# Will this change to a Trainium2 kernel pass its check?

The kernel runs 4 model parts in a row (lintf, samvit, mingru, tinystar) on the 8 cores of one Trainium2 chip. It is written with Tile and Bass and kept as a source tree under src/, which a build step joins into one file. The check builds it, runs it in the instruction-level simulator with the race detector on, and compares the outputs with a reference. The source before the change passes.

## The change

~~~diff
--- a/src/common/stream.py
+++ b/src/common/stream.py
@@ -1,7 +1,7 @@
 from src.common.isa import F32
 from src.common.lanes import Mark
 RING = 32
-IN_FLIGHT = 1_100_000
+IN_FLIGHT = 4_000_000
 LARGE = 60_000
 class Batch:
     def __init__(self, name, loads, queue="sync"):
@@ -16,8 +16,6 @@
         self.count, self.live, self.done, self.flying = [0] * RING, {}, [], []
     def add(self, batches):
         self.order += batches
-    def add_first(self, batches):
-        self.order[:0] = batches
     def through(self, name, after=None):
         self.hold(after)
         while True:
--- a/src/lintf/loads.py
+++ b/src/lintf/loads.py
@@ -17,7 +17,7 @@
     up, down = tiled(i("w_mup")), i("w_mdown").rearrange("(k p) n -> p k n", p=128)
     ups = [Batch(f"l.up{k}", [(t("l.up")[:, k, :], up[:, k, :])]) for k in range(4)]
     vec = wide_loads([i(n) for n in C.WIDE_M], t("l.wide_m")) + tall_loads([i("b_mup")], t("l.tall"))
-    out += [ups[0], Batch("l.vec", vec), Batch("l.rows2", rows[3:]), *ups[1:]]
+    out += [Batch("l.vec", vec), Batch("l.rows2", rows[3:]), *ups]
     out += [Batch(f"l.down{c}", pieces(t("l.down"), down, 8 * c, 8 * c + 8, 4)) for c in range(2)]
     return out
 
--- a/src/lintf/mix.py
+++ b/src/lintf/mix.py
@@ -46,11 +46,10 @@
     b = p.act.after(high).copy(t("l.mT")[:, 2:4, :], src(3))
     p.bank[2].free, p.bank[3].free = a, b
     return [a, b]
-def stage(p, k, states, idle):
+def stage(p, k, states):
     q = queries(p, k)
     residual(p)
-    idle(p)
-    spin(p, 4, 3)
+    spin(p, 4, 5)
     state = summed(p, states)
     mT = ratio(p, q, state)
     return chain(p, p.bank[RESIDUAL].ap, rows_by(p.t("l.mT"), p.t("l.wo"), ALL), [mT, p.stream.mark("l.wo")], part="next")
--- a/src/mingru/windows.py
+++ b/src/mingru/windows.py
@@ -12,9 +12,9 @@
 def stage(p, halves):
     t, fold, src = p.t, p.t("m.fold"), p.t("s.halves")
     low, twin, high = p.bank[0], p.bank[1], p.bank[2]
-    a = chain(p, low.ap[:N, :], [(fold, src[:, 0:512])], halves)
-    b = chain(p, twin.ap[:N, :], [(fold, src[:, 0:512])])
-    c = chain(p, high.ap[:N, 0:256], [(fold, src[:, 512:768])])
+    a = chain(p, low.ap[:N, :], [(fold, src[:, 0:512])], [halves, low.free])
+    b = chain(p, twin.ap[:N, :], [(fold, src[:, 0:512])], twin.free)
+    c = chain(p, high.ap[:N, 0:256], [(fold, src[:, 512:768])], high.free)
     y = p.dve.after(a).tensor_copy(t("m.y1")[:, 0:512], low.ap[:N, :])
     total, root = t("m.total")[:, 0:1], t("m.total")[:, 1:2]
     s = p.act.after(b).activation(t("m.junk"), twin.ap[:N, :], FN.Square, accum_out=total)
--- a/src/schedule.py
+++ b/src/schedule.py
@@ -29,14 +29,12 @@
     first, second = s_loads.batches(p, core)
     m_own, m_late = m_loads.batches(p)
     vec, kn, vn, t_first, t_late = t_loads.batches(p, core)
-    p.stream.add_first(first[:2] + m_own[:1] + [vec])
-    for batches in (first[2:], second, m_own[1:], [kn], m_late, t_first, [vn], t_late):
+    for batches in (first, second, m_own[:1], [vec], m_own[1:], [kn], m_late, t_first, [vn], t_late):
         p.stream.add(batches)
 def ahead(p):
-    s_attend.ahead(p)
     m_scan.ahead(p)
     t_query.ahead(p)
-    p.dve.after(p.stream.mark("t.vec")).tensor_scalar(p.t("t.eighth"), p.t("t.rows")[0:2, :], 0.125, None, ALU.mult)
+    p.dve.tensor_scalar(p.t("t.eighth"), p.t("t.rows")[0:2, :], 0.125, None, ALU.mult)
 def run(tc, ins, outs):
     with ExitStack() as stack, tc.manual_schedule():
         p = Program(tc, ins, outs, PLAN, stack)
@@ -45,20 +43,20 @@
         side = nc.vector.snap(nc.vector.partition_id() // 4)
         p.gathered = slots.gathered(p)
         with p.section("lintf"):
-            p.stream.through("l.up0")
+            p.stream.through("l.rows2")
             core = nc.sync.partition_id()
             fill(p, core)
-            p.stream.through("t.vec")
             consts.make(p)
             nc.gpsimd.remote_dma_hostgen_rebase()
             k, mine = l_attend.stage(p)
             states = exchange.gather(p, "states", t("l.states"), t("l.mine").rearrange("p j f -> p (j f)"), mine)
-            p.stream.through("l.down1", after=states.here)
-            y = l_mlp.stage(p, l_mix.stage(p, k, states, ahead))
+            p.stream.through("s.rows", after=states.here)
+            y = l_mlp.stage(p, l_mix.stage(p, k, states))
             warm.spin(p, 0, 10)
             rows = exchange.swap(p, "rows", t("l.pair")[:, 0, :], t("l.pair")[:, 1, :], y)
             p.stream.through("s.far", after=rows.here)
         with p.section("samvit"):
+            s_attend.ahead(p)
             s_attend.prepare(p)
             qk, v = s_attend.stage(p, side)
             m_windows.prepare(p)
@@ -71,6 +69,7 @@
             p.stream.through("m.gate", after=halves.here)
         with p.section("mingru"):
             p.act.engine.preload_act_table(FN.Silu)
+            ahead(p)
             piece, y1 = m_windows.stage(p, None)
             pieces = exchange.gather(p, "pieces", t("m.pieces"), t("m.piece").rearrange("p k r -> p (k r)"), piece)
             p.stream.through("m.up", after=pieces.here)
~~~

## Review

The change touches the load stream, the l.up order, the place of ahead, and waits in src/mingru/windows.py. How does src/common/stream.py issue loads, count semaphores and bound the bytes in flight?

~~~text
$ cat -n src/common/stream.py | sed -n '1,80p'
1	from src.common.isa import F32
2	from src.common.lanes import Mark
3	RING = 32
4	IN_FLIGHT = 1_100_000
5	LARGE = 60_000
6	class Batch:
7	    def __init__(self, name, loads, queue="sync"):
8	        self.name, self.loads, self.queue = name, loads, queue
9	class Stream:
10	    def __init__(self, program):
11	        self.nc = program.nc
12	        self.ring = [program.tc.alloc_semaphore(f"load{i}") for i in range(RING)]
13	        self.order, self.issued = [], 0
14	        self.begin()
15	    def begin(self):
16	        self.count, self.live, self.done, self.flying = [0] * RING, {}, [], []
17	    def add(self, batches):
18	        self.order += batches
19	    def add_first(self, batches):
20	        self.order[:0] = batches
21	    def through(self, name, after=None):
22	        self.hold(after)
23	        while True:
24	            batch = self.order.pop(0)
25	            self.issue(batch)
26	            if batch.name == name:
27	                return
28	    def hold(self, mark):
29	        if mark is not None:
30	            self.nc.sync.wait_ge(mark.sem, mark.count)
31	    def issue(self, batch):
32	        large = size_of(batch.loads[0][0]) >= LARGE
33	        groups = [[load] for load in batch.loads] if large else [batch.loads]
34	        self.live[batch.name] = [self.load(group, getattr(self.nc, batch.queue)) for group in groups]
35	    def load(self, loads, engine):
36	        slot = self.issued % RING
37	        self.issued += 1
38	        if self.count[slot]:
39	            engine.wait_ge(self.ring[slot], self.count[slot])
40	        self.count[slot] += 16 * len(loads)
41	        mark = Mark(self.ring[slot], self.count[slot])
42	        if engine is self.nc.sync:
43	            self.make_room(sum(size_of(dst) for dst, _ in loads), mark)
44	        for dst, src in loads:
45	            engine.dma_start(out=dst, in_=src).then_inc(self.ring[slot], 16)
46	        self.done += [(mark, dst) for dst, _ in loads]
47	        return mark
48	    def make_room(self, size, mark):
49	        while self.flying and sum(n for n, _ in self.flying) + size > IN_FLIGHT:
50	            _, oldest = self.flying.pop(0)
51	            self.nc.sync.wait_ge(oldest.sem, oldest.count)
52	        self.flying.append((size, mark))
53	    def mark(self, *names):
54	        return [self.live.get(n) for n in names]
55	    def finish(self, done):
56	        for mark, ap in self.done:
57	            t = ap.tensor
58	            done.setdefault((mark.sem, mark.count), []).append(t[tuple(slice(None) for _ in t.shape)])
59	def size_of(ap):
60	    n = 4 if ap.dtype == F32 else 2
61	    for k in ap.shape:
62	        n *= k
63	    return n
~~~

The stream issues batches in list order, waits the ring slot before reuse at line 39, and bounds bytes only for nc.sync at line 42. begin resets the counts and live. Possible hazards: mark returning None for an unissued batch, bank reuse. In which order does src/schedule.py run the sections and loads?

~~~text
$ cat -n src/schedule.py | sed -n '1,80p'
1	from contextlib import ExitStack
2	from src.common import consts, exchange, outputs, slots, warm
3	from src.common.isa import ALU, FN
4	from src.common.program import Program
5	from src.lintf import attend as l_attend
6	from src.lintf import loads as l_loads
7	from src.lintf import mix as l_mix
8	from src.lintf import mlp as l_mlp
9	from src.lintf import plan as l_plan
10	from src.mingru import loads as m_loads
11	from src.mingru import mlp as m_mlp
12	from src.mingru import plan as m_plan
13	from src.mingru import scan as m_scan
14	from src.mingru import windows as m_windows
15	from src.samvit import attend as s_attend
16	from src.samvit import loads as s_loads
17	from src.samvit import mlp as s_mlp
18	from src.samvit import plan as s_plan
19	from src.samvit import scores as s_scores
20	from src.tinystar import attend as t_attend
21	from src.tinystar import keys as t_keys
22	from src.tinystar import loads as t_loads
23	from src.tinystar import mlp as t_mlp
24	from src.tinystar import plan as t_plan
25	from src.tinystar import query as t_query
26	from src.tinystar import total as t_total
27	PLAN = [*consts.PLAN, *slots.PLAN, *l_plan.PLAN, *s_plan.PLAN, *m_plan.PLAN, *t_plan.PLAN]
28	def fill(p, core):
29	    first, second = s_loads.batches(p, core)
30	    m_own, m_late = m_loads.batches(p)
31	    vec, kn, vn, t_first, t_late = t_loads.batches(p, core)
32	    p.stream.add_first(first[:2] + m_own[:1] + [vec])
33	    for batches in (first[2:], second, m_own[1:], [kn], m_late, t_first, [vn], t_late):
34	        p.stream.add(batches)
35	def ahead(p):
36	    s_attend.ahead(p)
37	    m_scan.ahead(p)
38	    t_query.ahead(p)
39	    p.dve.after(p.stream.mark("t.vec")).tensor_scalar(p.t("t.eighth"), p.t("t.rows")[0:2, :], 0.125, None, ALU.mult)
40	def run(tc, ins, outs):
41	    with ExitStack() as stack, tc.manual_schedule():
42	        p = Program(tc, ins, outs, PLAN, stack)
43	        t, nc = p.t, p.nc
44	        p.stream.add(l_loads.batches(p))
45	        side = nc.vector.snap(nc.vector.partition_id() // 4)
46	        p.gathered = slots.gathered(p)
47	        with p.section("lintf"):
48	            p.stream.through("l.up0")
49	            core = nc.sync.partition_id()
50	            fill(p, core)
51	            p.stream.through("t.vec")
52	            consts.make(p)
53	            nc.gpsimd.remote_dma_hostgen_rebase()
54	            k, mine = l_attend.stage(p)
55	            states = exchange.gather(p, "states", t("l.states"), t("l.mine").rearrange("p j f -> p (j f)"), mine)
56	            p.stream.through("l.down1", after=states.here)
57	            y = l_mlp.stage(p, l_mix.stage(p, k, states, ahead))
58	            warm.spin(p, 0, 10)
59	            rows = exchange.swap(p, "rows", t("l.pair")[:, 0, :], t("l.pair")[:, 1, :], y)
60	            p.stream.through("s.far", after=rows.here)
61	        with p.section("samvit"):
62	            s_attend.prepare(p)
63	            qk, v = s_attend.stage(p, side)
64	            m_windows.prepare(p)
65	            mT = s_scores.stage(p, qk, v)
66	            heads = exchange.swap(p, "heads", t("s.other"), t("s.mT").rearrange("p j r -> p (j r)"), mT)
67	            p.stream.through("s.down1", after=heads.here)
68	            s_mlp.early(p, mT)
69	            part = s_mlp.stage(p, heads)
70	            halves = exchange.scatter(p, "halves", t("s.halves"), t("s.part"), part, "R (m S j) c -> S (R m j) c", m=4, j=4)
71	            p.stream.through("m.gate", after=halves.here)
72	        with p.section("mingru"):
73	            p.act.engine.preload_act_table(FN.Silu)
74	            piece, y1 = m_windows.stage(p, None)
75	            pieces = exchange.gather(p, "pieces", t("m.pieces"), t("m.piece").rearrange("p k r -> p (k r)"), piece)
76	            p.stream.through("m.up", after=pieces.here)
77	            t_keys.turn(p, range(0, 12), (4, 5, 6, 7), t_keys.double(p))
78	            warm.spin(p, 1, 7)
79	            g = m_scan.stage(p, pieces)
80	            trail = exchange.scatter(p, "trail", t("m.gT"), t("m.g"), g)
~~~

The lintf part stops at l.up0, then at t.vec, then at l.down1 (lines 48 to 56); the diff stops at l.rows2 and then at s.rows. s_attend.ahead moves from the lintf section to the start of samvit, and the rest of ahead to the mingru section, after the stop at m.gate. What batches does src/samvit/loads.py hold, and which of them are first and second?

~~~text
$ cat -n src/samvit/loads.py | sed -n '1,25p'
1	from concourse import bass
2	from src.common.stream import Batch
3	from src.common.vectors import pieces, tall_loads, tiled, wide_loads
4	from src.samvit import config as C
5	def batches(p, core):
6	    i, t = (lambda n: p.ins["samvit_" + n]), p.t
7	    w = lambda name, src: Batch("s." + name, list(zip((t("s." + name)[:, 0:4, :], t("s." + name)[:, 4:6, :]), tiled(i(src), joined=True))))
8	    half = core // 4
9	    halves = i("w_o").rearrange("(a k p) n -> a p k n", a=2, p=128)
10	    pick = lambda a: halves[bass.ds(a, 1), :, :, :].rearrange("a p k n -> (a p) k n")
11	    up, down = tiled(i("w_up")), i("w_down").rearrange("(k p) n -> p k n", p=128)
12	    first = [
13	        Batch("s.vec", wide_loads([i(n) for n in C.WIDE], t("s.wide")) + tall_loads([i(n) for n in C.TALL], t("s.tall"))),
14	        Batch("s.rows", wide_loads([i(n) for n in C.ROWS], t("s.rows"))),
15	        Batch("s.hank", [(t("s.hank"), bass.AP(i("pos_bias").tensor, 384, [[1, 128], [1023, 6], [1, 128]]))]),
16	        w("wq", "w_q"),
17	        w("wk", "w_k"),
18	        w("wv", "w_v"),
19	        Batch("s.own", [(t("s.own"), pick(half))]),
20	        Batch("s.far", [(t("s.far"), pick(1 - half))]),
21	        *[Batch(f"s.up{c}", pieces(t("s.up"), up, 2 * c, 2 * c + 2, 1)) for c in range(3)],
22	    ]
23	    return first, [
24	        *[Batch(f"s.down{c}", pieces(t("s.down"), down, 6 * c, 6 * c + 6, 2)) for c in range(2)],
25	    ]
~~~

How does src/common/program.py open a section and end it?

~~~text
$ cat -n src/common/program.py | sed -n '1,50p'
1	from contextlib import contextmanager
2	from src.common.arena import Arena
3	from src.common.lanes import EPOCH, Lane
4	from src.common.stream import Stream
5	class Bank:
6	    def __init__(self, ap):
7	        self.ap, self.free = ap, None
8	class Program:
9	    def __init__(self, tc, ins, outs, plan, stack):
10	        self.tc, self.nc = tc, tc.nc
11	        nc = tc.nc
12	        self.ins = {k: v[tuple(slice(None) for _ in v.shape)] for k, v in ins.items()}
13	        self.outs = [v[:, :] for v in outs]
14	        engines = dict(pe=nc.tensor, act=nc.scalar, dve=nc.vector, pool=nc.gpsimd)
15	        self.lanes = {k: Lane(k, e, tc.alloc_semaphore("lane_" + k)) for k, e in engines.items()}
16	        self.pe, self.act, self.dve, self.pool = (self.lanes[k] for k in engines)
17	        self.arena = Arena(tc, plan, stack)
18	        self.pairs = self.arena.pairs
19	        self.bank = [Bank(self.pairs[i // 2][:, i % 2, :]) for i in range(8)]
20	        self.stream = Stream(self)
21	        self.entered = False
22	    def t(self, name):
23	        return self.arena.ap(name)
24	    @contextmanager
25	    def section(self, name):
26	        done = {}
27	        EPOCH[0] += 1
28	        with self.tc.tile_critical(name=name, done=done):
29	            for lane in self.lanes.values():
30	                lane.begin()
31	            for bank in self.bank:
32	                bank.free = None
33	            self.stream.begin()
34	            self.finished, self.foreign = {}, []
35	            yield
36	            self.stream.finish(done)
37	            for sem, count, ap in self.foreign:
38	                done.setdefault((sem, count), []).append(whole(ap))
39	            for lane in self.lanes.values():
40	                assert lane.covered, f"{name}: the last instructions of {lane.name} raise nothing"
41	                if lane.count:
42	                    late = [whole(a) for n, a in lane.touched.items() if n not in self.finished]
43	                    done.setdefault((lane.sem, lane.count), []).extend(late)
44	            for tensor, mark in self.finished.values():
45	                done.setdefault((mark.sem, mark.count), []).append(tensor)
46	    def finish(self, ap, mark):
47	        self.finished[ap.tensor.name] = (whole(ap), mark)
48	def whole(ap):
49	    t = ap.tensor
50	    return t[tuple(slice(None) for _ in t.shape)]
~~~

How does src/common/lanes.py wait and mark, and what does after do with None or with a list of marks?

~~~text
$ cat -n src/common/lanes.py | sed -n '1,38p'
1	EPOCH = [0]
2	class Mark:
3	    def __init__(self, sem, count):
4	        self.sem, self.count, self.epoch = sem, count, EPOCH[0]
5	class Quiet:
6	    def __init__(self, lane):
7	        self.lane = lane
8	    def __getattr__(self, op):
9	        return lambda *args, **how: self.lane.issue(op, False, args, how)
10	class Lane:
11	    def __init__(self, name, engine, sem):
12	        self.name, self.engine, self.sem = name, engine, sem
13	        self.quiet = Quiet(self)
14	        self.begin()
15	    def begin(self):
16	        self.count, self.covered, self.seen, self.touched = 0, True, {}, {}
17	    def after(self, *marks):
18	        for m in marks:
19	            if isinstance(m, (list, tuple)):
20	                self.after(*m)
21	            elif m is not None and m.epoch == EPOCH[0] and self.seen.get(id(m.sem), 0) < m.count:
22	                self.engine.wait_ge(m.sem, m.count)
23	                self.seen[id(m.sem)] = m.count
24	        return self
25	    def issue(self, op, marked, args, how):
26	        for a in (*args, *how.values()):
27	            tensor = getattr(a, "tensor", None)
28	            if tensor is not None and tensor.name not in self.touched:
29	                self.touched[tensor.name] = a
30	        inst = getattr(self.engine, op)(*args, **how)
31	        self.covered = marked
32	        if not marked:
33	            return None
34	        inst.then_inc(self.sem, 1)
35	        self.count += 1
36	        return Mark(self.sem, self.count)
37	    def __getattr__(self, op):
38	        return lambda *args, **how: self.issue(op, True, args, how)
~~~

A mark of an earlier epoch gives no wait in after (lanes.py line 21), and bank.free is reset per section (program.py line 32). Hazards now: ahead runs across sections, banks 0 to 2 may be shared, more bytes fly. Which banks and tiles does ahead in src/mingru/scan.py write, and which marks does it await?

~~~text
$ cat -n src/mingru/scan.py | sed -n '1,26p'
1	from src.common.isa import ALU, FN
2	from src.common.mm import chain
3	from src.common.vectors import columns
4	from src.mingru import config as C
5	def ahead(p):
6	    t = p.t
7	    m = columns(p, t("m.cols")[:, 0:2], [(t("m.vec"), [slice(0, 128)])], 2, p.stream.mark("m.vec"), p.act)
8	    p.pool.after(m).tensor_scalar(t("m.cols")[:, 2:3], t("m.cols")[:, 1:2], C.SHIFT, 0.5, ALU.add, ALU.mult)
9	def stage(p, pieces):
10	    t, cols = p.t, p.t("m.cols")
11	    f, u, y = (p.bank[b].ap[:, 0 : C.LENGTH] for b in (4, 5, 6))
12	    x = t("m.pieces").rearrange("p r (k m j) -> p k m r j", k=4, j=4)
13	    over = lambda w: [(w[:, k, :], x[:, k, 0:10, :, :]) for k in range(4)]
14	    mf, mu, my = chain(p, f, over(t("m.wf")), [pieces.there, p.stream.mark("m.wf", "m.wu", "m.wy"), [p.bank[b].free for b in (4, 5, 6)]]), chain(p, u, over(t("m.wu"))), chain(p, y, over(t("m.wy")))
15	    th, keep, feed, trail, side = (t("m." + n) for n in ("th", "keep", "feed", "trail", "side"))
16	    a = p.act.after(mf).activation(th, f, FN.Tanh, bias=cols[:, 2:3], scale=0.5)
17	    k = p.dve.after(a).tensor_scalar(keep, th, 0.5, 0.5, ALU.mult, ALU.add)
18	    b = p.pool.after(a).tensor_scalar(feed, th, -0.5, 0.5, ALU.mult, ALU.add)
19	    d = p.dve.after(mu, b).scalar_tensor_tensor(feed, u, cols[:, 0:1], feed, ALU.add, ALU.mult)
20	    s = p.act.after(my).activation(side, y, FN.Silu)
21	    d = p.dve.after(k, d).tensor_tensor_scan(trail, keep, feed, 0.0, ALU.mult, ALU.add)
22	    split = lambda x, first, n: x[:, first : first + 8 * n].rearrange("p (m s j) -> p s m j", s=8, j=4)
23	    for c, (dst, first, n) in enumerate(((slice(0, C.CRIT), 8 * C.REST, C.CRIT), (slice(C.CRIT, C.ROWS), 0, C.REST))):
24	        out = t("m.g")[:, :, dst].rearrange("p s (m j) -> p s m j", j=4)
25	        m = p.dve.after(d, s).tensor_tensor(out, split(trail, first, n), split(side, first, n), ALU.mult)
26	    return m
~~~

What do ahead, prepare and stage in src/samvit/attend.py await, and which banks do they use in the samvit section?

~~~text
$ cat -n src/samvit/attend.py | sed -n '1,53p'
1	from concourse import bass
2	from src.common.isa import ALU, FN
3	from src.common.mm import bias_row, chain, cols_by, rows_by
4	from src.common.norm import centred, statistics
5	from src.common.turn import bf16, scaled, turn
6	from src.common.vectors import JOINED, REPEATED, SIX, columns
7	from src.common.warm import spin
8	from src.samvit import config as C
9	EVEN, ODD = 5, 6
10	Q_BANKS, K_BANKS = (2, 3, 7), (0, 1, 2)
11	def ahead(p):
12	    parts = [(p.t("s.wide"), JOINED), (p.t("s.wide"), SIX), (p.t("s.tall"), [slice(0, 128)])]
13	    columns(p, p.t("s.cols"), parts, 1, p.stream.mark("s.vec"), p.act)
14	def prepare(p):
15	    t = p.t
16	    p.act.engine.preload_act_table(FN.Exp)
17	    p.dve.tensor_scalar(t("s.half")[:2, :], t("s.rows")[:2, :], 0.5, None, ALU.mult)
18	    for par, b in enumerate((EVEN, ODD)):
19	        chain(p, p.bank[b].ap[:, 0:384], [(t("flip"), t("s.hank")[:, par::2, :])], part="first")
20	def norm(p, side):
21	    t, cols = p.t, p.t("s.cols")
22	    x = t("s.x").rearrange("p a f -> p (a f)")
23	    m = p.dve.tensor_copy(t("s.x"), t("l.pair")[:, bass.ds(side, 1), :])
24	    spin(p, 4, 2, m)
25	    root = statistics(p, x, C.CHUNKS, t("stat"), t("mean"), t("root")[:, 0:1], C.EPS, m)
26	    xn = centred(p, t("s.xn")[:, 0:512], x, t("mean"), t("root")[:, 0:1], root)
27	    turned = turn(p, t("s.xn")[:, 0:512], (1, 0), (REPEATED[4:6], REPEATED[0:4]), xn)[::-1]
28	    marks = []
29	    for lane, bank, tiles in ((p.dve, 0, range(0, 4)), (p.act, 1, range(4, 6))):
30	        for n, i in enumerate(tiles):
31	            m = scaled(p, lane, t("s.hT")[:, i, :], bf16(p.bank[bank])[:, n * 128 : n * 128 + 128],
32	                       C.column(cols, C.TILES_A, i, C.GAIN_A), C.column(cols, C.TILES_A, i, C.BIAS_A), turned[bank])
33	        p.bank[bank].free = m
34	        marks.append(m)
35	    return marks
36	def project(p, hT):
37	    t, cols = p.t, p.t("s.cols")
38	    vb = p.bank[4]
39	    for j in range(3):
40	        s = slice(j * 128, j * 128 + 128)
41	        qb, kb = p.bank[Q_BANKS[j]], p.bank[K_BANKS[j]]
42	        q = chain(p, qb.ap[:, 0:128], cols_by(t("s.hT"), t("s.wq"), s), [hT, qb.free])
43	        q = p.dve.after(q).tensor_scalar(t("s.qT")[:, j, :], qb.ap[:, 0:128], cols[:, C.BIAS_Q + j : C.BIAS_Q + j + 1], C.SCALE, ALU.add, ALU.mult)
44	        k = chain(p, kb.ap[:, 0:128], cols_by(t("s.hT"), t("s.wk"), s), kb.free)
45	        k = p.act.after(k).activation(t("s.kT")[:, j, :], kb.ap[:, 0:128], FN.Identity, bias=cols[:, C.BIAS_K + j : C.BIAS_K + j + 1])
46	        qb.free, kb.free = q, k
47	    v = chain(p, vb.ap[:, 0:384], rows_by(t("s.hT"), t("s.wv"), slice(0, 384)) + [bias_row(p, t("s.rows"), C.ROW_V, slice(0, 384), 128)])
48	    v = p.dve.after(v).tensor_copy(t("s.v"), vb.ap[:, 0:384].rearrange("p (h f) -> p h f", h=6))
49	    vb.free = v
50	    p.stream.through("s.up2", after=hT[0])
51	    return [q, k], v
52	def stage(p, side):
53	    return project(p, norm(p, side))
~~~

What do prepare and stage in src/mingru/windows.py read, and does a change of bank.free reach the squares and copies after the three chains?

~~~text
$ cat -n src/mingru/windows.py | sed -n '1,29p'
1	from src.common.isa import ALU, FN
2	from src.common.mm import chain
3	from src.common.turn import bf16, turn
4	from src.common.vectors import FOUR
5	from src.mingru import config as C
6	N = C.OWN
7	def prepare(p):
8	    t, ident = p.t, p.t("ident")
9	    p.pool.tensor_tensor(t("m.fold"), ident[:, 0:64], ident[:, 64:128], ALU.add)
10	    p.pool.tensor_copy(t("m.order")[:, 0 : C.CRIT], ident[:N, C.REST : C.ROWS])
11	    p.pool.tensor_copy(t("m.order")[:, C.CRIT : C.ROWS], ident[:N, 0 : C.REST])
12	def stage(p, halves):
13	    t, fold, src = p.t, p.t("m.fold"), p.t("s.halves")
14	    low, twin, high = p.bank[0], p.bank[1], p.bank[2]
15	    a = chain(p, low.ap[:N, :], [(fold, src[:, 0:512])], halves)
16	    b = chain(p, twin.ap[:N, :], [(fold, src[:, 0:512])])
17	    c = chain(p, high.ap[:N, 0:256], [(fold, src[:, 512:768])])
18	    y = p.dve.after(a).tensor_copy(t("m.y1")[:, 0:512], low.ap[:N, :])
19	    total, root = t("m.total")[:, 0:1], t("m.total")[:, 1:2]
20	    s = p.act.after(b).activation(t("m.junk"), twin.ap[:N, :], FN.Square, accum_out=total)
21	    s = p.dve.after(s).tensor_scalar(root, total, 1.0 / C.WIDTH, C.EPS, ALU.mult, ALU.add)
22	    s = p.pool.after(s).tensor_tensor(root, root, t("half")[:N, :], ALU.pow)
23	    xn = p.dve.after(y, s).scalar_tensor_tensor(t("m.xn"), t("m.y1")[:, 0:512], root, t("m.ga"), ALU.mult, ALU.mult)
24	    c = p.act.after(c).copy(t("m.y1")[:, 512:768], high.ap[:N, 0:256])
25	    (m,) = turn(p, t("m.xn"), (3,), (FOUR,), xn)
26	    turned = bf16(p.bank[3])[:, 0 : 4 * N].rearrange("p (k r) -> p k r", k=4)
27	    piece = p.dve.after(m).tensor_copy(t("m.piece"), turned[:, :, 0 : C.SENT])
28	    low.free, twin.free, high.free, p.bank[3].free = y, s, c, piece
29	    return piece, c
~~~

The diff has the chains at windows.py lines 15 to 17 now awaiting bank.free. The numbers after parts in columns are 1 in samvit and 2 in mingru. Does columns in src/common/vectors.py use them as banks, await the earlier free and set it?

~~~text
$ cat -n src/common/vectors.py | sed -n '1,36p'
1	from src.common.isa import BF16
2	def every(step, k, start=0):
3	    return slice(start + k, start + 128 * step, step)
4	FOUR = [every(4, k) for k in range(4)]
5	SIX = [every(6, k) for k in range(6)]
6	JOINED = FOUR + [every(2, k, 512) for k in range(2)]
7	REPEATED = FOUR + [every(2, k) for k in range(2)]
8	def tiled(src, joined=False):
9	    if joined:
10	        return [src[0:512, :].rearrange("(p k) n -> p k n", k=4), src[512:768, :].rearrange("(p k) n -> p k n", k=2)]
11	    return src.rearrange("(p k) n -> p k n", p=128)
12	def pieces(tile, src, first, last, step):
13	    return [(tile[:, k : k + step, :], src[:, k : k + step, :]) for k in range(first, last, step)]
14	def wide_loads(vectors, stack):
15	    return [(stack[i : i + 1, : v.shape[0]], v.rearrange("(a n) -> a n", a=1)) for i, v in enumerate(vectors)]
16	def tall_loads(vectors, stack):
17	    loads, at = [], 0
18	    for v in vectors:
19	        n = v.shape[0] // 128
20	        loads.append((stack[at : at + n, :], v.rearrange("(a n) -> a n", n=128)))
21	        at += n
22	    assert at == stack.shape[0]
23	    return loads
24	def columns(p, cols, parts, bank, ready, lane):
25	    dst = p.bank[bank].ap.bitcast(BF16)
26	    at, todo = 0, [(stack, s) for stack, slices in parts for s in slices]
27	    for i, (stack, s) in enumerate(todo):
28	        rows = stack.shape[0]
29	        step = rows + rows % 2
30	        lane_ = p.pe.after(ready, p.ident_ready, p.bank[bank].free)
31	        m = (lane_ if i == len(todo) - 1 else lane_.quiet).transpose(dst[:, at : at + rows], stack[:, s], p.t("ident")[:rows, :rows])
32	        at += step
33	    src = dst[:, 0:at]
34	    out = lane.after(m).copy(cols[:, 0:at], src) if lane is p.act else lane.after(m).tensor_copy(cols[:, 0:at], src)
35	    p.bank[bank].free = out
36	    return out
~~~

Does turn in src/common/turn.py await bank.free before the transposes, in banks 1, 0 and 3?

~~~text
$ cat -n src/common/turn.py | sed -n '1,20p'
1	from src.common.isa import ALU, BF16, FN
2	def bf16(bank, rows=128):
3	    return bank.ap.bitcast(BF16)[:rows, :]
4	def turn(p, src, banks, tiles, ready):
5	    rows, marks = src.shape[0], []
6	    ident = p.t("ident")[:rows, :rows]
7	    for b, ks in zip(banks, tiles):
8	        dst = bf16(p.bank[b])
9	        for n, s in enumerate(ks):
10	            last = n == len(ks) - 1
11	            lane = p.pe.after(ready, p.bank[b].free)
12	            m = (lane if last else lane.quiet).transpose(dst[:, n * rows : (n + 1) * rows], src[:, s], ident)
13	        marks.append(m)
14	    return marks
15	def scaled(p, lane, out, src, gain, bias, mark):
16	    if lane is p.dve:
17	        if bias is None:
18	            return lane.after(mark).tensor_scalar(out, src, gain, None, ALU.mult)
19	        return lane.after(mark).tensor_scalar(out, src, gain, bias, ALU.mult, ALU.add)
20	    return lane.after(mark).activation(out, src, FN.Identity, bias=0.0 if bias is None else bias, scale=gain)
~~~

columns and turn both await bank.free and columns sets it to the copy. Which banks does src/lintf/mlp.py use after mix, with or without a wait on bank.free?

~~~text
$ cat -n src/lintf/mlp.py | sed -n '1,34p'
1	from src.common.gelu import up_gelu
2	from src.common.isa import FN
3	from src.common.mm import bias_row, chain
4	from src.common.norm import centred, statistics
5	from src.common.turn import bf16, scaled, turn
6	from src.common.vectors import FOUR
7	from src.common.warm import spin
8	from src.lintf import config as C
9	from src.lintf.mix import ALL, RESIDUAL
10	def norm(p, x1):
11	    t, cols, bank = p.t, p.t("l.cols"), p.bank[RESIDUAL]
12	    root = statistics(p, bank.ap, [ALL], t("stat"), t("mean"), t("root")[:, 0:1], C.EPS, x1)
13	    xn = centred(p, t("l.xn"), bank.ap, t("mean"), t("root")[:, 0:1], root)
14	    bank.free = xn
15	    low, high = turn(p, t("l.xn"), (4, 5), (FOUR[0:2], FOUR[2:4]), xn)
16	    marks = []
17	    for lane, b, turned, first in ((p.dve, 4, low, 0), (p.act, 5, high, 2)):
18	        for n in range(2):
19	            k = first + n
20	            m = scaled(p, lane, t("l.h2T")[:, k, :], bf16(p.bank[b])[:, n * 128 : n * 128 + 128],
21	                       C.column(cols, C.NORM_M, k, C.GAIN), C.column(cols, C.NORM_M, k, C.BIAS), turned)
22	        p.bank[b].free = m
23	        marks.append(m)
24	    return marks
25	def stage(p, x1):
26	    t, bank = p.t, p.bank[RESIDUAL]
27	    p.act.engine.preload_act_table(FN.Gelu_apprx_tanh)
28	    spin(p, 4, 6)
29	    h2 = norm(p, x1)
30	    p.stream.through("s.wv", after=h2[0])
31	    hid = up_gelu(p, t("l.hid"), t("l.h2T"), t("l.up"), t("l.cols"), C.BIAS_UP, (0, 1, 2, 3), h2, [p.stream.mark("l.up0", "l.up1", "l.up2", "l.up3")] * 4)
32	    steps = [(t("l.hid")[:, j, :], t("l.down")[:, j, :], hid[j], p.stream.mark(f"l.down{j // 8}")) for j in range(16)]
33	    m = chain(p, bank.ap, [bias_row(p, t("l.rows"), C.ROW_DOWN, ALL, 128)] + steps, bank.free, part="next")
34	    return p.dve.after(m).tensor_copy(t("l.pair")[:, 1, :], bank.ap)
~~~

l_mlp line 30 stops at s.wv, which still follows s.rows in the new list. Where else do src lines call through, mark or early?

~~~text
$ grep -rnE 'stream\.(through|mark|hold)|early\(|ahead\(|ident_ready|\.quiet\b|add_first' src
src/tinystar/query.py:8:def ahead(p):
src/tinystar/query.py:11:    columns(p, t("t.cols"), parts, 3, p.stream.mark("t.vec"), p.act)
src/tinystar/query.py:14:    pool.after(p.stream.mark("t.vec")).tensor_copy(t("t.sel"), t("t.pick"))
src/tinystar/query.py:28:        m = (lane if n == 5 else lane.quiet).transpose(dst[:, n * B : n * B + B], xn[:, s], p.t("ident")[:B, :B])
src/tinystar/query.py:39:    p.stream.through("t.down", after=hT)
src/tinystar/query.py:74:            m = (lane if b == seqs[-1] else lane.quiet).matmul(out, t("ident")[:B, b : b + 1], t("t.vnew"), start=True, stop=True)
src/tinystar/query.py:81:    p.bank[bank].free = p.dve.after(m, p.stream.mark("t.vn")).tensor_copy(dst, src)
src/tinystar/mlp.py:12:    m = turned_product(p, p.bank[1], t("t.wo"), [(k, t("t.mT")[:, k, :]) for k in range(6)], B, 6, [mT, p.stream.mark("t.wo")], onto=True)
src/tinystar/mlp.py:28:    hid = up_gelu(p, t("t.hid"), x, t("t.up"), t("t.cols"), C.BIAS_UP, (0, 1, 2), h2s.there, [p.stream.mark("t.up")] * 3, per_bank=1)
src/tinystar/mlp.py:31:        steps = [(t("t.sel"), t("t.x1")[:, C.COLS[c]]), bias_row(p, t("t.eighth"), C.ROW_DOWN, C.COLS[c], C.TOTAL)] + [(t("t.hid")[:, j, :], t("t.down")[:, j, C.COLS[c]], hid[j], p.stream.mark("t.down")) for j in range(3)]
src/tinystar/attend.py:16:            m = (lane if last else lane.quiet).matmul(pair[out, half, 0:384], t("t.qq")[lo : lo + 64, b, :], t("t.kT")[lo : lo + 64, b, :, :].rearrange("p i n -> p (i n)"), start=True, stop=True)
src/tinystar/attend.py:32:        k = (lane if j == 5 else lane.quiet).transpose(dst[:, j, :], t("t.pr")[:, g, j % 2, a : a + 128], t("ident"))
src/tinystar/attend.py:41:            lane = p.pe.after(m, p.stream.mark("t.vn"), v if j == 5 else None, p.bank[MIX].free)
src/tinystar/attend.py:43:            r = (lane if last else lane.quiet).matmul(out[rows, :], t("t.prT")[:n, g, j, rows], t("t.vn")[:n, b, j, :], start=j == 0, stop=j == 5)
src/tinystar/attend.py:53:        k = (lane if g == 2 else lane.quiet).transpose(dst[:, 128 * g : 128 * g + 128], t("t.mix")[:, g, :], t("ident"))
src/tinystar/attend.py:72:    early(p)
src/tinystar/residual.py:8:def early(p):
src/tinystar/residual.py:16:            m = (lane if j == 5 and b is bias[1] else lane.quiet).matmul(out, a, b, start=start, stop=True, skip_group_check=True)
src/tinystar/keys.py:10:            m = (lane if i == 2 else lane.quiet).transpose(dst[:, i * 128 : i * 128 + 128], src, t("ident"))
src/samvit/mlp.py:12:def early(p, mT):
src/samvit/mlp.py:23:        x1 = chain(p, out, [(other[:, k, :], t("s.far")[:, k, C.COLS[c]]) for k in range(3)], [heads.there, p.stream.mark("s.far")], part="next")
src/samvit/mlp.py:46:    p.stream.through("t.kn", after=h2[0])
src/samvit/mlp.py:47:    hid = up_gelu(p, t("s.hid"), t("s.h2T"), t("s.up"), t("s.cols"), C.BIAS_UP, (0, 1, 6, 7), h2, [p.stream.mark("s.up0", "s.up1", "s.up2")] * 3)
src/samvit/mlp.py:50:        steps += [(t("s.hid")[:, j, :], t("s.down")[:, j, C.COLS[c]], hid[j], p.stream.mark(f"s.down{j // 6}")) for j in range(12)]
src/samvit/scores.py:10:        m = (lane if j == 2 else lane.quiet).matmul(bank.ap[:, j * 128 : j * 128 + 128], t("s.qT")[lo : lo + 64, j, :], t("s.kT")[lo : lo + 64, j, :], start=False, stop=True, skip_group_check=True)
src/samvit/scores.py:32:        m = (lane if j == 2 else lane.quiet).transpose(dst[:, j, :], t("s.pr")[:, par, j, :], t("ident"))
src/samvit/scores.py:52:            m = (lane if last else lane.quiet).matmul(out[par * 64 : par * 64 + 64, j, :], t("s.v")[:, 2 * j + par, :], t("s.prT")[:, par, j, :], start=True, stop=True)
src/samvit/attend.py:11:def ahead(p):
src/samvit/attend.py:13:    columns(p, p.t("s.cols"), parts, 1, p.stream.mark("s.vec"), p.act)
src/samvit/attend.py:50:    p.stream.through("s.up2", after=hT[0])
src/schedule.py:32:    p.stream.add_first(first[:2] + m_own[:1] + [vec])
src/schedule.py:35:def ahead(p):
src/schedule.py:36:    s_attend.ahead(p)
src/schedule.py:37:    m_scan.ahead(p)
src/schedule.py:38:    t_query.ahead(p)
src/schedule.py:39:    p.dve.after(p.stream.mark("t.vec")).tensor_scalar(p.t("t.eighth"), p.t("t.rows")[0:2, :], 0.125, None, ALU.mult)
src/schedule.py:48:            p.stream.through("l.up0")
src/schedule.py:51:            p.stream.through("t.vec")
src/schedule.py:56:            p.stream.through("l.down1", after=states.here)
src/schedule.py:60:            p.stream.through("s.far", after=rows.here)
(81 lines in all)
~~~

The grep showed src/samvit/mlp.py line 46 stopping at t.kn, so m.vec and t.vec are issued in samvit before mingru reads them. Does the check pass with no refusal, race or wrong value?

## Verdict

1. The change loads s.vec and s.rows in lintf after the l batches and before s.wv and s.far, m.vec and t.vec in samvit, moves the ahead calls, raises IN_FLIGHT and adds bank waits.
2. Stops: after s.rows follow s.wv (lintf/mlp.py 30), s.far, s.up2, s.down1, t.kn (samvit/mlp.py 46) and m.gate, so each stop finds its batch.
3. Column data: s.cols was an earlier section's result. Now columns sets bank 1 free to the scalar copy, turn awaits it for bank 1 before bank 0, and the vector engine awaits bank 0.
4. Mingru: columns use banks 2 and 3. The chain on bank 2 now awaits high.free, turn awaits bank 3. The pool write of m.cols precedes the pool power at windows.py 22, which reaches scan.py 16 through vector and tensor engines.
5. IN_FLIGHT: ring reuse still waits at stream.py 39, and a through call with after= still waits for that mark before it issues its batches.
6. Left open: the boundary code was not read. The marks of t.vec, m.vec and s.vec are void in the next section, but stream.finish hands each load to done. This weighs most and likely holds, since s.own already crosses that way.

Forecast: passes.

## The check

~~~text
tile_stack_lintf_samvit_mingru_tinystar.py: 46 modules, 1575 lines
Relative error of output 0 in the simulator: 2.730e-03
Relative error of output 1 in the simulator: 4.127e-03
Relative error of output 2 in the simulator: 5.179e-03
Relative error of output 3 in the simulator: 6.184e-03
1 passed
~~~

## What the pass rests on

The change passed, with errors of at most 6.184e-03. The boundary question stays unanswered by printed lines. Among the lines the change touches, high.free at windows.py line 17 guards bank 2. Does the race detector object once only that wait is gone?

After the change m_scan.ahead runs in the mingru section before windows.stage, with t_query.ahead and the t.eighth instruction between them. Its columns call transposes m.vec into bank 2, which the scalar engine copies to m.cols. The third fold chain of windows.py then writes columns 0 to 255 of the same bank from the tensor engine. The high.free mark is the scalar copy. Without it the tensor engine has awaited no mark of the scalar engine in this section before that chain, so the overwrite and the copy are unordered, and the race detector should report them on bank 2.

~~~diff
--- a/src/mingru/windows.py
+++ b/src/mingru/windows.py
@@ -14,7 +14,7 @@
     low, twin, high = p.bank[0], p.bank[1], p.bank[2]
     a = chain(p, low.ap[:N, :], [(fold, src[:, 0:512])], [halves, low.free])
     b = chain(p, twin.ap[:N, :], [(fold, src[:, 0:512])], twin.free)
-    c = chain(p, high.ap[:N, 0:256], [(fold, src[:, 512:768])], high.free)
+    c = chain(p, high.ap[:N, 0:256], [(fold, src[:, 512:768])])
     y = p.dve.after(a).tensor_copy(t("m.y1")[:, 0:512], low.ap[:N, :])
     total, root = t("m.total")[:, 0:1], t("m.total")[:, 1:2]
     s = p.act.after(b).activation(t("m.junk"), twin.ap[:N, :], FN.Square, accum_out=total)
~~~

The build should succeed, and the race detector should raise PsumBankConflict in the mingru section between the scalar engine's read of bank 2 (pair1) for m.cols and the tensor engine's fold matmul into it.

~~~text
tile_stack_lintf_samvit_mingru_tinystar.py: 46 modules, 1575 lines
E   concourse.bass_interp.WorkerRaceCondition: Worker process crashed during simulation: 2 (exit code 1), 3 (exit code 1), 4 (exit code 1), 5 (exit code 1), 7 (exit code 1)
E   Worker 2 raised bass_rust.PsumBankConflict: PSUM bank conflict (core 1): PE WRITE(pair1) and the earlier Activation READ(pair1) both use PSUM bank 2, partitions 0-31, and nothing orders them: the earlier instruction is Activation instruction #68 and engine PE is only synchronized with Activation instructions through #67. Two engines may not access one 2048-byte PSUM bank within the same 32-partition quadrant at the same time, reads included and whether or not their bytes overlap (here partitions 0-127 on Activation and 0-63 on PE): the bank is one single-ported RAM per partition and the hardware does not arbitrate. On trn2 the NEFF runs to completion and NRT reports TRAINIUM_NC_ERROR_TYPE_PSUM_COLLISION (NRT_EXEC_COMPLETED_WITH_ERR, code 1004), a colliding read can return corrupted data and a colliding Activation or DVE write is mostly dropped; measured for every pairing of a PE write, an Activation read or write and a DVE read or write in one block, clean across quadrants and across banks. Order the two with a semaphore wait, or put them on different banks. (neuron-cc's schedule
E   Prior Instruction I-1916 : ACT TensorCopy wait:S[lane_pe]>=64 out=[dt.float32@timed_kernel/m.cols_1913_set:[[3, 128], [1, 2]]] in=[dt.bfloat16@pair1_set:[[2048, 128], [1, 2]]]  update:S[lane_act]++1 layer=timed_kernel
E   Current Instruction I-1944 :  PE Matmult out=[dt.float32@pair1_set:[[1024, 64], [1, 256]]] in=[dt.bfloat16@timed_kernel/s.halves_1860_set+512:[[768, 128], [1, 256]], dt.bfloat16@timed_kernel/m.fold_1135_set:[[64, 128], [1, 64]]] start_tensor_calc=True stop_tensor_calc=True tile_size=(128, 64) tile_position=(0, 0)  update:S[lane_pe]++1 layer=timed_kernel
E   Prior READ AP: PhysicalAccessPattern(ap=[[2048, 128], [1, 2]], offset=0, dtype=dt.bfloat16, dynamic_ap_info=None, memref='pair1', memsetref='pair1_set', shape_register=None, bass_ap=None)
E   Current WRITE AP: PhysicalAccessPattern(ap=[[1024, 64], [1, 256]], offset=0, dtype=dt.float32, dynamic_ap_info=None, memref='pair1', memsetref='pair1_set', shape_register=None, bass_ap=None)
E   Prior Instruction Traceback:
E     File "test_sim_stack_lintf_samvit_mingru_tinystar.py", line 1161, in test_tile_stack_lintf_samvit_mingru_tinystar
E       _rtest()
E     File "test_sim_stack_lintf_samvit_mingru_tinystar.py", line 867, in test_tile_stack_lintf_samvit_mingru_tinystar
E       _ret = tile_stack_lintf_samvit_mingru_tinystar_kernel(tc, ins, outs)
E     File "src/main.py:16, in tile_stack_lintf_samvit_mingru_tinystar_kernel
E       schedule__run(tc, ins, outs)
E     File "src/schedule.py:72, in schedule__run
E       schedule__ahead(p)
E     File "src/schedule.py:35, in schedule__ahead
E       mingru_scan__ahead(p)
E     File "src/mingru/scan.py:7, in mingru_scan__ahead
E       m = common_vectors__columns(p, t("m.cols")[:, 0:2], [(t("m.vec"), [slice(0, 128)])], 2, p.stream.mark("m.vec"), p.act)
E     File "src/common/vectors.py:34, in common_vectors__columns
E       out = lane.after(m).copy(cols[:, 0:at], src) if lane is p.act else lane.after(m).tensor_copy(cols[:, 0:at], src)
E     File "src/common/lanes.py:38, in <lambda>
E       return lambda *args, **how: self.issue(op, True, args, how)
E     File "src/common/lanes.py:30, in issue
E       inst = getattr(self.engine, op)(*args, **how)
E   Current Instruction Traceback:
E     File "test_sim_stack_lintf_samvit_mingru_tinystar.py", line 1161, in test_tile_stack_lintf_samvit_mingru_tinystar
E       _rtest()
E     File "test_sim_stack_lintf_samvit_mingru_tinystar.py", line 867, in test_tile_stack_lintf_samvit_mingru_tinystar
E       _ret = tile_stack_lintf_samvit_mingru_tinystar_kernel(tc, ins, outs)
E     File "src/main.py:16, in tile_stack_lintf_samvit_mingru_tinystar_kernel
E       schedule__run(tc, ins, outs)
E     File "src/schedule.py:73, in schedule__run
E       piece, y1 = mingru_windows__stage(p, None)
E     File "src/mingru/windows.py:17, in mingru_windows__stage
E       c = common_mm__chain(p, high.ap[:mingru_windows__N, 0:256], [(fold, src[:, 512:768])])
E     File "src/common/mm.py:5, in common_mm__chain
E       m = (lane if last else lane.quiet).matmul(out, a, b, start=part != "next" and i == 0, stop=last, skip_group_check=part is not None)
E     File "src/common/lanes.py:38, in <lambda>
E       return lambda *args, **how: self.issue(op, True, args, how)
E     File "src/common/lanes.py:30, in issue
E       inst = getattr(self.engine, op)(*args, **how)
E   (The other workers' errors are in this exception's `raised`, and on stderr.)
1 failed
~~~

## Why

In the changed kernel, columns in src/common/vectors.py leaves in bank.free the mark of the scalar engine's copy from bank 2 into m.cols. The third fold chain of src/mingru/windows.py awaits it as high.free before the tensor engine writes that bank. That kernel passed. With only this wait removed, worker 2 reported PsumBankConflict: nothing orders the fold matmul after the copy on bank 2. The runs do not isolate the moved loads, the waits on banks 0 and 1, IN_FLIGHT or the section boundary. To carry away: the kernel held where the tensor engine, before its next write to bank 2 after the m.cols copy, had awaited that copy's mark or a later count of the scalar engine, and failed where the fold chain into bank 2 followed the moved copy without that wait.

Read before the verdict: src/common/stream.py:1-80, src/schedule.py:1-80, src/samvit/loads.py:1-25, src/common/program.py:1-50, src/common/lanes.py:1-38, src/mingru/scan.py:1-26, src/samvit/attend.py:1-53, src/mingru/windows.py:1-29, src/common/vectors.py:1-36, src/common/turn.py:1-20, src/lintf/mlp.py:1-34.
